# Will this change to a Trainium2 kernel pass its check?

The kernel runs 3 model parts in a row (qformer, siglip, santa) on the 8 cores of one Trainium2 chip. It is written with Tile and Bass and kept as a source tree under src/, which a build step joins into one file. The check builds it, runs it in the instruction-level simulator with the race detector on, and compares the outputs with a reference. The source before the change passes.

## The change

~~~diff
--- a/src/santa/layer.py
+++ b/src/santa/layer.py
@@ -12,18 +12,18 @@
     return gate
 def columns(kit, plan, wires, pack, received):
     with section(kit, "santa_project") as s:
-        turned = attention.turn_keys(s, plan, (2, 3, 4, 5), (0, 1, 6, 7))
+        joined = project.join(s, plan, 6)
+        project.start(s, plan)
+        turned = attention.turn_keys(s, plan, (0, 1, 2), (0, 1, 7))
         keys = attention.keep_keys(s, plan, turned, "act")
-        joined = project.join(s, plan, 4)
-        pace(s, 6, 3)
-        project.start(s, plan)
+        pace(s, 5, 3)
         arrived = project.arrive(s, plan, pack, received)
         s.wait("pe", joined)
         sent = project.project(s, plan, arrived)
         s.keep([sent], plan.sent)
-        s.banks(keys, 0, 1, 6, 7)
+        s.banks(keys, 0, 1, 7)
         s.banks([sent], 2, 3)
-        s.banks([joined], 4)
+        s.banks([joined], 6)
         s.rest(received, plan.hT, plan.w, plan.b, plan.k, plan.kT, pack.cols)
         s.rest(kit.consts.eye, kit.consts.ones)
     wires.post("qkv", [scatter(plan.received[:, :, :], plan.sent[:, :], "R (S b) n -> S b R n")])
@@ -32,16 +32,18 @@
     with section(kit, "santa_attention") as s:
         s.gate(delay=LEAVE)
         attention.start_scores(s, plan)
-        pace(s, 5, 0)
+        turned = attention.turn_keys(s, plan, (3, 4, 5), (0, 1, 7))
+        keys = attention.keep_keys(s, plan, turned, "act")
+        pace(s, 3, 2)
         *ready, values = attention.spread(s, plan)
         warm(s, 2, 0)
-        scored = attention.scores(s, plan, ready)
+        scored = attention.scores(s, plan, [*ready, *keys])
         exps, last, mixed = attention.attend(s, plan, scored, values)
         s.keep([mixed], plan.mix)
-        s.banks([mixed], 0, 3, 4)
+        s.banks([mixed], 0, 1, 3, 4)
         s.banks([exps[1]], 5, 6)
         s.banks([last], 7)
-        s.rest(plan.received, plan.q, plan.k_row, plan.kT, plan.v, plan.p, plan.pT, plan.own, plan.far)
+        s.rest(plan.received, plan.q, plan.k, plan.k_row, plan.kT, plan.v, plan.p, plan.pT, plan.own, plan.far)
         s.rest(*plan.soft.tensors, kit.consts.eye)
     wires.post("mix", [gather(plan.all_mix[:, :, :], plan.mix[:, :], ROWS)])
 def finish(kit, plan, wires, x):
--- a/src/santa/loads.py
+++ b/src/santa/loads.py
@@ -2,13 +2,14 @@
 from src.santa import config as c
 def source(kit, plan):
     ins = kit.ins
+    tiles = [ins["santa_" + name].rearrange("(k p) n -> k (p n)", p=128) for name in ("w_k", "w_v")]
+    spots = [plan.w_kv[i * c.TILES : (i + 1) * c.TILES, :] for i in range(2)]
+    yield "w_kv of santa", plan.w_kv, [*zip(spots, tiles)]
+    yield "w_q of santa", plan.w, [(plan.w[:, :, 0 : c.COLS], ins["santa_w_q"].rearrange("(k p) n -> p k n", p=128))]
     k, v = (ins[f"santa_{name}_past"][:, 0, :, :] for name in "kv")
     yield "k of santa", plan.k, [(plan.k[:, :, :, :], k.rearrange("(m i) (p j) e -> (i p) m j e", i=2, j=5))]
     pairs, rest = v[:, 0:256, :].rearrange("b (p j) e -> p b j e", j=2), v[:, 256:320, :].rearrange("b s e -> s b e")
     yield "v of santa", plan.v, [(plan.v[:, :, 0:2, :], pairs), (plan.v[0:64, :, 2, :], rest)]
-    tiles = [ins["santa_" + name].rearrange("(k p) n -> k (p n)", p=128) for name in ("w_k", "w_v")]
-    yield "w_kv of santa", plan.w_kv, [(plan.w_kv[:, i, :], tile) for i, tile in enumerate(tiles)]
-    yield "w_q of santa", plan.w, [(plan.w[:, :, 0 : c.COLS], ins["santa_w_q"].rearrange("(k p) n -> p k n", p=128))]
     yield by_rows("w_o of santa", plan.w_o, ins["santa_w_o"])
 def late_vectors(kit, pack):
     for name in ("g_a", "b_a"):
--- a/src/santa/plan.py
+++ b/src/santa/plan.py
@@ -7,7 +7,6 @@
         lay = kit.line_up
         for name, tensor in {
             **lay("a4", {"t_w": bf(128, c.TILES, c.COLS + 2 * c.THIN)}),
-            **lay("a2", {"w_kv": bf(c.TILES, 2, 128 * c.THIN)}),
             **lay("a3", {"t_k": bf(128, 6, 5, 128), "t_v": bf(128, c.BLOCK, 3, 128)}),
             **lay("act", {"t_kT": bf(128, c.BLOCK, c.KEYS), "t_w_o": bf(128, c.TILES, c.COLS)}),
             **lay("kv", {"t_hT": bf(128, c.TILES, c.ROWS), "t_q": bf(128, c.BLOCK, 32), "k_row": bf(c.BLOCK, 128)}),
@@ -24,6 +23,7 @@
                 },
                 at=22080,
             ),
+            **lay("out", {"w_kv": bf(2 * c.TILES, 128 * c.THIN)}),
             **lay("out", {"t_all_y2": bf(c.ROWS, 8, c.COLS)}),
         }.items():
             setattr(self, name.removeprefix("t_"), tensor)
--- a/src/santa/project.py
+++ b/src/santa/project.py
@@ -4,11 +4,11 @@
     out, n = s.kit.f32(2)[: c.ROWS, : c.COLS + 2 * c.THIN], c.ROWS
     s.op("pe", (), s.kit.pe.matmul, out, s.kit.consts.ones[:, :n], plan.b[:, :], start=True, stop=False)
 def turn_kv(s, plan, bank):
-    spots = s.kit.bf16(bank)[:, : 2 * c.THIN * c.TILES].rearrange("p (i n k) -> p i n k", i=2, n=c.THIN)
-    return flips(s, [(spots[:, i, n, :], plan.w_kv[:, i, n :: c.THIN]) for i in range(2) for n in range(c.THIN)])
+    spots = s.kit.bf16(bank)[:, : 2 * c.THIN * c.TILES].rearrange("p (n i) -> p n i", n=c.THIN)
+    return flips(s, [(spots[:, n, :], plan.w_kv[:, n :: c.THIN]) for n in range(c.THIN)])
 def join(s, plan, bank):
-    turned = s.kit.bf16(bank)[:, : 2 * c.THIN * c.TILES].rearrange("p (n k) -> p k n", k=c.TILES)
-    return copy(s, "dve", plan.w[:, :, c.COLS :], turned)
+    turned = s.kit.bf16(bank)[:, : 2 * c.THIN * c.TILES].rearrange("p (n i k) -> p k i n", i=2, k=c.TILES)
+    return copy(s, "dve", plan.w[:, :, c.COLS :].rearrange("p k (i n) -> p k i n", i=2), turned)
 def arrive(s, plan, pack, received):
     grouped = received[:, 0:6, :].rearrange("p R (k r) -> p k R r", k=c.ONCE_TILES)
     marks = []
--- a/src/siglip/layer.py
+++ b/src/siglip/layer.py
@@ -1,7 +1,6 @@
 from src.common.exchange import gather, scatter
 from src.common.matmul import pace, preload, touch
 from src.common.order import LEAVE, section
-from src.santa import attention as keys_ahead
 from src.santa import config as after
 from src.santa import project
 from src.siglip import attention, close, fold, mlp
@@ -27,7 +26,7 @@
     wires.post("mix3", [scatter(plan.all_a[:, :, :], plan.mix_a[:, :, :], "R p S n -> S p R n"), thin])
 def feed_forward(kit, plan, wires, stream, all_y0):
     rows, sums, banks = (5, 6, 7), (3, 4, 2), (6, 7, 0, 1, 5)
-    stream.batch("v of santa", kit.lines.opened + 1)
+    stream.batch("w_q of santa", kit.lines.opened + 1)
     with section(kit, "siglip_feed_forward") as s:
         s.gate(delay=LEAVE)
         preload(s, kit.ACT.Gelu_apprx_tanh)
@@ -56,29 +55,26 @@
         s.rest(kit.consts.eye, kit.consts.power, kit.consts.eye4, kit.consts.ones, kit.consts.ones4, kit.consts.zeros)
     wires.post("parts3", [scatter(plan.parts[:, :], plan.part[:, :], "R (S r) n -> S (R r) n")])
 def hand_over(kit, plan, wires, stream, next_plan, gate):
-    stream.batch("w_q of santa", gate)
+    stream.batch("k of santa", gate)
     with section(kit, "siglip_fold") as s:
         preload(s, kit.ACT.Exp)
-        turned = keys_ahead.turn_keys(s, next_plan, (0, 1), (6, 7))
-        pace(s, 6, 0)
+        weights = project.turn_kv(s, next_plan, 6)
+        pace(s, 8, 0)
         summed, rows = fold.rows(s, plan, (3, 4, 2))
         s.keep(summed[2:], plan.parts)
-        pace(s, 2, 1)
-        s.wait("pe", *rows)
-        weights = project.turn_kv(s, next_plan, 4)
-        pace(s, 2, 1)
-        keys = keys_ahead.keep_keys(s, next_plan, turned, "act")
+        pace(s, 10, 1)
         done = fold.hand_over(s, plan, 5, after.EPS, rows)
         s.keep([done], plan.xn3T)
         s.keep(rows, plan.y1)
-        s.banks(rows, 3, 2)
-        s.banks([*rows, weights], 4)
+        s.banks(rows, 3, 2, 4)
+        s.banks([weights], 6)
         s.banks([done], 5)
-        s.banks(keys, 6, 7)
-        s.rest(plan.y1, plan.wide, next_plan.k, next_plan.kT, next_plan.w_kv, *plan.stats.tensors[:4])
+        s.rest(plan.y1, plan.wide, next_plan.w_kv, *plan.stats.tensors[:4])
         s.rest(kit.consts.fold, kit.consts.eye, kit.consts.power)
     wires.post("xn3", [gather(plan.all_xn3T[:, :, :], plan.xn3T[:, :], "R p n -> S p R n")])
+    stream.batch("v of santa", kit.lines.opened + 1)
     with section(kit, "siglip_widen") as s:
+        s.gate(delay=LEAVE)
         s.keep([fold.widen(s, plan)], plan.y1_wide, plan.y1)
     wires.post("cols3", [scatter(plan.x2_cols[:, :], plan.y1_wide[:, :], "R r (S n) -> S (R r) n")])
 def rows_out(kit, plan, wires):
~~~

## Review

The change moves key turning between sections, re-lays w_kv and reorders the loads. What do the sections santa_project and santa_attention in src/santa/layer.py hold before the change?

~~~text
$ cat -n src/santa/layer.py | sed -n '1,80p'
1	from src.common.exchange import gather, scatter
2	from src.common.matmul import pace, touch, warm
3	from src.common.order import LEAVE, section
4	from src.santa import attention, close, project
5	from src.santa.plan import distances
6	ROWS = "R p n -> S p R n"
7	def prepare(kit, plan):
8	    with section(kit, "santa_prepare") as s:
9	        gate = s.gate(delay=LEAVE)
10	        s.keep([s.op("pool", (), kit.pool.memset, plan.q[:, :, :], 0.0)], plan.q)
11	        distances(s, plan)
12	    return gate
13	def columns(kit, plan, wires, pack, received):
14	    with section(kit, "santa_project") as s:
15	        turned = attention.turn_keys(s, plan, (2, 3, 4, 5), (0, 1, 6, 7))
16	        keys = attention.keep_keys(s, plan, turned, "act")
17	        joined = project.join(s, plan, 4)
18	        pace(s, 6, 3)
19	        project.start(s, plan)
20	        arrived = project.arrive(s, plan, pack, received)
21	        s.wait("pe", joined)
22	        sent = project.project(s, plan, arrived)
23	        s.keep([sent], plan.sent)
24	        s.banks(keys, 0, 1, 6, 7)
25	        s.banks([sent], 2, 3)
26	        s.banks([joined], 4)
27	        s.rest(received, plan.hT, plan.w, plan.b, plan.k, plan.kT, pack.cols)
28	        s.rest(kit.consts.eye, kit.consts.ones)
29	    wires.post("qkv", [scatter(plan.received[:, :, :], plan.sent[:, :], "R (S b) n -> S b R n")])
30	def attend(kit, plan, wires, stream):
31	    stream.batch("w_o of santa", kit.lines.opened + 1)
32	    with section(kit, "santa_attention") as s:
33	        s.gate(delay=LEAVE)
34	        attention.start_scores(s, plan)
35	        pace(s, 5, 0)
36	        *ready, values = attention.spread(s, plan)
37	        warm(s, 2, 0)
38	        scored = attention.scores(s, plan, ready)
39	        exps, last, mixed = attention.attend(s, plan, scored, values)
40	        s.keep([mixed], plan.mix)
41	        s.banks([mixed], 0, 3, 4)
42	        s.banks([exps[1]], 5, 6)
43	        s.banks([last], 7)
44	        s.rest(plan.received, plan.q, plan.k_row, plan.kT, plan.v, plan.p, plan.pT, plan.own, plan.far)
45	        s.rest(*plan.soft.tensors, kit.consts.eye)
46	    wires.post("mix", [gather(plan.all_mix[:, :, :], plan.mix[:, :], ROWS)])
47	def finish(kit, plan, wires, x):
48	    with section(kit, "santa_close") as s:
49	        warm(s, 2, 2)
50	        close.residual(s, plan, x)
51	        touch(s, 2, plan.w_o[:, 15, :])
52	        pace(s, 8, 2)
53	        done = close.project(s, plan)
54	        s.keep([done], plan.y2)
55	        s.banks([done], 1, 2)
56	        s.rest(x, plan.all_mix, plan.w_o, plan.b_o, kit.consts.eye, kit.consts.ones)
57	    wires.to_first("y2", lambda rank: [(plan.all_y2[:, rank, :], plan.y2[:, :])])
58	def output(kit, plan):
59	    kit.sp.dma_start(kit.outs[2][:, :].rearrange("p (R n) -> p R n", R=8), plan.all_y2[:, :, :])
~~~

The lines showed santa_project with four key groups turned in banks 0, 1, 6, 7, and santa_attention with banks 0, 3, 4 closed on mixed, 5, 6 on exps[1] and 7 on last. Which banks, engines and marks do the turn_keys, keep_keys, start_scores, spread, scores and attend steps use?

~~~text
$ cat -n src/santa/attention.py | sed -n '1,80p'
1	from src.common.matmul import chain, copy, flips, warm
2	from src.common.softmax import expo, inverse, peak, share
3	from src.santa import config as c
4	LAST = slice(0, c.KEYS - 256)
5	NEW = slice(64, 64 + c.BLOCK)
6	def turn_keys(s, plan, pairs, banks):
7	    turned = []
8	    for m, number in zip(pairs, banks):
9	        bank = s.kit.bf16(number)[:, : 5 * 128]
10	        done = flips(s, [(bank[:, j * 128 : (j + 1) * 128], plan.k[:, m, j, :]) for j in range(5)])
11	        turned.append((m, bank.rearrange("p (j i n) -> p i n j", j=5, i=2), done))
12	    return turned
13	def keep_keys(s, plan, turned, engine):
14	    marks = []
15	    for m, bank, done in turned:
16	        for i in range(2):
17	            out = plan.kT[:, 2 * m + i, : c.PAST].rearrange("p (n j) -> p n j", j=5)
18	            mark = copy(s, engine, out, bank[:, i, :, :], [done])
19	        marks.append(mark)
20	    return marks
21	def spread(s, plan):
22	    kit, thin = s.kit, c.THIN
23	    part = lambda at: plan.received[:, :, c.COLS + at : c.COLS + at + thin]
24	    row = copy(s, "act", plan.k_row[:, :].rearrange("p (R n) -> p R n", R=8), part(0))
25	    values = part(thin).unsqueeze(1).to_broadcast([c.BLOCK, c.BLOCK, 8, thin])
26	    v_out = copy(s, "act", plan.v[NEW, :, 2, :].rearrange("p b (R n) -> p b R n", R=8), values)
27	    heads = kit.bf16(3)[:, : c.HEADS * c.BLOCK]
28	    own = [plan.received[:, g // 2, g % 2 * 128 : g % 2 * 128 + 128] for g in range(c.HEADS)]
29	    flipped = flips(s, [(heads[:, g * c.BLOCK : (g + 1) * c.BLOCK], query) for g, query in enumerate(own)])
30	    turned = kit.bf16(4)[:, : c.BLOCK]
31	    key = flips(s, [(turned, plan.k_row[:, :])], [row])
32	    by_pair = heads.rearrange("p (g m i) -> p i m g", g=c.HEADS, i=2)
33	    for i in range(2):
34	        q_out = copy(s, "dve", plan.q[:, i::2, 16 * i : 16 * i + 16], by_pair[:, i, :, :], [flipped], scale=c.SCALE)
35	    k_out = copy(s, "dve", plan.kT[:, :, c.PAST :], turned.unsqueeze(1).to_broadcast([128, c.BLOCK, c.BLOCK]), [key])
36	    return q_out, k_out, v_out
37	def regions(kit):
38	    return [kit.f32((5, 6)[m // 4])[m % 4 * 32 : m % 4 * 32 + 32, : c.KEYS] for m in range(6)]
39	def start_scores(s, plan):
40	    for m, out in enumerate(regions(s.kit)):
41	        chain(s, out, [(plan.own[:, :], plan.far[:, m, :])], stop=False)
42	def scores(s, plan, spread_marks):
43	    kit, marks = s.kit, []
44	    s.wait("pe", *spread_marks)
45	    for m, out in enumerate(regions(kit)):
46	        marks.append(chain(s, out, [(plan.q[:, b, :], plan.kT[:, b, :]) for b in (2 * m, 2 * m + 1)], start=False))
47	    return marks[3], marks[5]
48	def attend(s, plan, scored, values):
49	    kit, soft = s.kit, plan.soft
50	    turned = kit.bf16(7)[:, : 3 * 192].rearrange("p (j n) -> p j n", j=3)
51	    parts = ((0, slice(0, 128)), (1, slice(0, 64)))
52	    at = [kit.f32((5, 6)[n])[rows, : c.KEYS] for n, rows in parts]
53	    warm(s, 3, 0)
54	    tops = [peak(s, soft, slice(n, n + 1), at[n], [scored[n]], rows) for n, rows in parts]
55	    exps = [expo(s, soft, n, plan.p[rows, n, :], at[n], [tops[n]], rows=rows) for n, rows in parts]
56	    for n, rows in parts:
57	        p = plan.p[rows, n, :]
58	        done = inverse(s, soft, slice(n, n + 1), [exps[n]], rows)
59	        shared = share(s, "dve", soft, n, p, [done], rows)
60	        cols = slice(128 * n, 128 * n + rows.stop)
61	        moves = [(turned[:, j, cols], p[:, j:256:2]) for j in range(2)]
62	        flipped = flips(s, [*moves, (turned[LAST, 2, cols], p[:, 256 : c.KEYS])], [shared])
63	    warm(s, 2, 0)
64	    first = copy(s, "dve", plan.pT[:, 0:2, :], turned[:, 0:2, :], [flipped])
65	    last = copy(s, "dve", plan.pT[LAST, 2, :], turned[LAST, 2, :])
66	    out = kit.f32(0)[:, : 12 * 16]
67	    s.wait("pe", last, values)
68	    for b in range(c.BLOCK):
69	        cols = slice(16 * b, 16 * b + 16)
70	        for j, rows in ((0, slice(0, 128)), (1, slice(0, 128)), (2, LAST)):
71	            ins = kit.pe.matmul(out[:, cols], plan.v[rows, b, j, :], plan.pT[rows, j, cols], start=j == 0, stop=j == 2)
72	    mixed = s.mark("pe", ins)
73	    return exps, last, copy(s, "dve", plan.mix[:, :], out, [mixed])
~~~

The lines showed turn_keys flipping five blocks per bank, keep_keys copying on the named engine, spread using banks 3 and 4, and the attend step writing bank 0 and bank 7. A call of warm with arguments 2 and 0 sits between spread and scores while bank 0 now holds key group 3. Which PSUM banks, if any, do the bodies of warm, pace, flips, copy and chain write, and do they read or take marks?

~~~text
$ cat -n src/common/matmul.py | sed -n '1,80p'
1	from concourse import mybir
2	ALU = mybir.AluOpType
3	ACT = mybir.ActivationFunctionType
4	def chain(s, out, pairs, after=(), start=True, stop=True, each=None):
5	    s.wait("pe", *after)
6	    last = len(pairs) - 1
7	    for i, (lhs_t, rhs) in enumerate(pairs):
8	        if each:
9	            s.wait("pe", each[i])
10	        ins = s.kit.pe.matmul(out, lhs_t, rhs, start=start and i == 0, stop=stop and i == last)
11	    return s.mark("pe", ins)
12	def flips(s, moves, after=(), base=0):
13	    s.wait("pe", *after)
14	    for out, in_ in moves:
15	        rows = slice(base, base + in_.shape[0])
16	        ins = s.kit.pe.transpose(out, in_, s.kit.consts.eye[rows, rows])
17	    return s.mark("pe", ins)
18	def columns(s, bank, pieces, out):
19	    kit = s.kit
20	    for col, first, row in pieces:
21	        spot = kit.f32(bank)[first : first + row.shape[1], col : col + 1]
22	        ins = kit.pe.matmul(spot, row, kit.consts.ones[:, 0:1], start=True, stop=True)
23	    made = s.mark("pe", ins)
24	    return lambda engine: copy(s, engine, out[:, :], kit.f32(bank)[:, : out.shape[1]], [made])
25	def add_col(s, engine, out, in_, col, after=(), scale=None):
26	    if engine == "act":
27	        return s.op("act", after, s.kit.act.activation, out, in_, ACT.Identity, bias=col)
28	    call = s.engines[engine].tensor_scalar
29	    if scale is None:
30	        return s.op(engine, after, call, out, in_, col, None, ALU.add)
31	    return s.op(engine, after, call, out, in_, col, scale, ALU.add, ALU.mult)
32	def preload(s, func, after=()):
33	    consts = s.kit.consts
34	    mark = s.op("act", after, s.kit.act.activation, consts.spill[:, :], consts.zeros[:, 0:1], func)
35	    s.keep([mark], consts.spill)
36	    if s.kit.fixed:
37	        s.keep([mark], consts.zeros)
38	    return mark
39	def warm(s, n, bank):
40	    zeros = s.kit.consts.zeros
41	    for _ in range(n):
42	        ins = s.kit.pe.matmul(s.kit.f32(bank), zeros[:, :128], zeros[:, :], start=True, stop=True)
43	    mark = s.mark("pe", ins)
44	    s.keep([mark], zeros)
45	    return mark
46	def touch(s, bank, weights):
47	    zeros, n = s.kit.consts.zeros, weights.shape[1]
48	    return chain(s, s.kit.f32(bank)[:, :n], [(zeros[:, :128], weights)])
49	PAUSE = 300
50	def pace(s, rounds, bank):
51	    kit, zeros = s.kit, s.kit.consts.zeros
52	    if s.count.get("pe"):
53	        s.wait("pe", ("pe", s.count["pe"]))
54	    kit.pe.nop(cycle_cnt=1)
55	    for k in range(rounds):
56	        ins = kit.pe.matmul(kit.f32(bank), zeros[:, :128], zeros[:, :], start=True, stop=True)
57	        if k < rounds - 1:
58	            kit.pe.nop(cycle_cnt=PAUSE)
59	    paced = s.mark("pe", ins)
60	    s.banks([paced], bank)
61	    s.keep([paced], zeros)
62	    return paced
63	def affine_col(s, engine, out, in_, gain, bias, after=()):
64	    if engine == "act":
65	        return s.op("act", after, s.kit.act.activation, out, in_, ACT.Identity, bias=bias, scale=gain)
66	    return s.op(engine, after, s.engines[engine].tensor_scalar, out, in_, gain, bias, ALU.mult, ALU.add)
67	def copy(s, engine, out, in_, after=(), scale=None):
68	    if scale is not None and engine != "act":
69	        return s.op(engine, after, s.engines[engine].tensor_scalar, out, in_, scale, None, ALU.mult)
70	    if engine == "act":
71	        return s.op("act", after, s.kit.act.activation, out, in_, ACT.Copy, scale=1.0 if scale is None else scale)
72	    return s.op(engine, after, s.engines[engine].tensor_copy, out, in_)
~~~

The lines showed warm writing the whole of its PSUM bank on PE, pace waiting for the PE count and then declaring its bank. Warm on bank 0 follows the key flip of spread, which waits on the row copy of the act engine queued behind keep_keys, so that order depends on Section. How do wait, gate, keep, banks and rest order one section against another?

~~~text
$ cat -n src/common/order.py | sed -n '1,80p'
1	from contextlib import contextmanager
2	ENGINES = ("pe", "act", "dve", "pool")
3	RING = 8
4	LEAVE = 2400
5	VECTORS = 3
6	class Lines:
7	    def __init__(self, tc):
8	        names = [*ENGINES, *(f"load{k}" for k in range(RING)), *(f"vec{k}" for k in range(VECTORS))]
9	        self.semaphores = {name: tc.alloc_semaphore(name) for name in names}
10	        self.gate, self.opened = tc.alloc_semaphore("gate"), 0
11	def whole(tensor):
12	    return tensor[tuple(slice(None) for _ in tensor.shape)]
13	class Section:
14	    def __init__(self, kit, lines, done):
15	        self.kit, self.lines, self.done = kit, lines, done
16	        self.count, self.reached, self.first, self.fixed = {}, {}, None, {}
17	        self.engines = {"pe": kit.pe, "act": kit.act, "dve": kit.dve, "pool": kit.pool, "sp": kit.sp}
18	    def mark(self, line, ins, by=1):
19	        ins.then_inc(self.lines[line], by)
20	        self.count[line] = self.count.get(line, 0) + by
21	        self.first = self.first or (line, self.count[line])
22	        return line, self.count[line]
23	    def wait(self, engine, *marks):
24	        for mark in marks:
25	            line, n = mark
26	            if self.reached.get((engine, line), 0) < n:
27	                self.engines[engine].wait_ge(self.lines[line], n)
28	                self.reached[engine, line] = n
29	    def op(self, engine, after, call, *args, **kwargs):
30	        self.wait(engine, *after)
31	        return self.mark(engine, call(*args, **kwargs))
32	    def gate(self, *marks, delay=0):
33	        self.wait("pool", *marks)
34	        lines = self.kit.lines
35	        self.kit.pool.nop(**({"cycle_cnt": delay} if delay else {})).then_inc(lines.gate, 1)
36	        lines.opened += 1
37	        return lines.opened
38	    def keep(self, marks, *tensors):
39	        for t in tensors:
40	            if id(t) in self.kit.fixed:
41	                self.fixed[id(t)] = t
42	        for line, n in marks:
43	            more = [whole(t) for t in tensors if id(t) not in self.fixed]
44	            self.done.setdefault((self.lines[line], n), []).extend(more)
45	    def rest(self, *tensors):
46	        self.keep([*self.count.items()], *tensors)
47	    def banks(self, marks, *numbers):
48	        self.keep(marks, *(self.kit.arena.banks[k] for k in numbers))
49	@contextmanager
50	def section(kit, name):
51	    done = {}
52	    with kit.tc.tile_critical(name=name, done=done):
53	        s = Section(kit, kit.lines.semaphores, done)
54	        yield s
55	        s.rest()
56	        if s.fixed:
57	            line, n = s.first
58	            done.setdefault((s.lines[line], n), []).extend(whole(t) for t in s.fixed.values())
~~~

Those lines showed section counts starting at zero each time and done entries keyed by semaphore and count. The change moves w_kv from zone a2 to zone out, on the plan line ahead of all_y2. Which tensors does the santa plan place in each zone and at which offsets?

~~~text
$ cat -n src/santa/plan.py | sed -n '1,60p'
1	from src.common.arena import BF16, F32
2	from src.common.softmax import Soft
3	from src.santa import config as c
4	class Plan:
5	    def __init__(self, kit, vec_at):
6	        bf = lambda *shape: (list(shape), BF16)
7	        lay = kit.line_up
8	        for name, tensor in {
9	            **lay("a4", {"t_w": bf(128, c.TILES, c.COLS + 2 * c.THIN)}),
10	            **lay("a2", {"w_kv": bf(c.TILES, 2, 128 * c.THIN)}),
11	            **lay("a3", {"t_k": bf(128, 6, 5, 128), "t_v": bf(128, c.BLOCK, 3, 128)}),
12	            **lay("act", {"t_kT": bf(128, c.BLOCK, c.KEYS), "t_w_o": bf(128, c.TILES, c.COLS)}),
13	            **lay("kv", {"t_hT": bf(128, c.TILES, c.ROWS), "t_q": bf(128, c.BLOCK, 32), "k_row": bf(c.BLOCK, 128)}),
14	            **lay("row", {"t_p": bf(128, 2, c.KEYS), "t_pT": bf(128, 3, c.BLOCK * c.HEADS)}),
15	            **lay("row", {"far": bf(2, 6, c.KEYS)}, at=7168),
16	            **lay(
17	                "wire",
18	                {
19	                    "t_sent": bf(c.ROWS, c.COLS + 2 * c.THIN),
20	                    "received": bf(c.BLOCK, 8, c.COLS + 2 * c.THIN),
21	                    "t_mix": bf(128, c.HEADS * c.BLOCK),
22	                    "t_all_mix": bf(128, 8, c.HEADS * c.BLOCK),
23	                    "t_y2": bf(c.ROWS, c.COLS),
24	                },
25	                at=22080,
26	            ),
27	            **lay("out", {"t_all_y2": bf(c.ROWS, 8, c.COLS)}),
28	        }.items():
29	            setattr(self, name.removeprefix("t_"), tensor)
30	        rows = {"t_b": bf(1, c.COLS + 2 * c.THIN), "t_b_o": bf(1, c.COLS)}
31	        rows |= {"own": bf(2, 32), "own32": ([2, 32], F32)}
32	        self.b, self.b_o, self.own, self.own32 = lay("vec", rows, vec_at).values()
33	        self.soft = Soft(kit, "sa", "vec", vec_at + 2048, 128, 2)
34	    def posts(self, before):
35	        return {
36	            "y1": [before.all_y1[:, :, :, :]],
37	            "qkv": [self.received[:, :, :]],
38	            "mix": [self.all_mix[:, :, :]],
39	            "y2": [self.all_y2[:, :, :]],
40	        }
41	def constants(s, plan):
42	    pool = s.kit.pool
43	    own = plan.own32[:, :].rearrange("p (j g) -> p j g", j=2)
44	    blank = s.op("pool", (), pool.memset, own, 0.0)
45	    select = {"out": own, "in_": own, "compare_op": s.kit.ALU.not_equal, "fill": 1.0, "base": 0}
46	    made = s.op("pool", [blank], pool.affine_select, **select, pattern=[[-1, 2], [0, 16]], channel_multiplier=1)
47	    done = s.op("pool", [made], pool.tensor_copy, plan.own[:, :], plan.own32[:, :])
48	    s.keep([done], plan.own, plan.own32)
49	def distances(s, plan):
50	    pool, new = s.kit.pool, plan.far[:, :, c.PAST :]
51	    s.op("pool", (), pool.memset, plan.far[:, :, : c.PAST], 0.0)
52	    blank = s.op("pool", (), pool.memset, new, c.FAR)
53	    select = {"out": new, "in_": new, "compare_op": s.kit.ALU.not_equal, "fill": 0.0, "base": 0}
54	    select |= {"pattern": [[2, 6], [-1, c.BLOCK]], "channel_multiplier": 1}
55	    s.keep([s.op("pool", [blank], pool.affine_select, **select)], plan.far)
~~~

How do the arena zones place tensors in bytes, and does line_up count offsets afresh on each call for the same zone?

~~~text
$ cat -n src/common/arena.py | sed -n '1,60p'
1	from concourse import mybir
2	BF16, F32 = mybir.dt.bfloat16, mybir.dt.float32
3	ZONES = {
4	    "const": 5120,
5	    "vec": 26624,
6	    "act": 21760,
7	    "a0": 22528,
8	    "a1": 22528,
9	    "a2": 26880,
10	    "a3": 18432,
11	    "a4": 9216,
12	    "kv": 7168,
13	    "row": 11264,
14	    "wire": 33792,
15	    "out": 4096,
16	}
17	BANKS = ((0, 1), (2,), (3,), (4, 5), (6, 7))
18	class Arena:
19	    def __init__(self, nc, slab):
20	        self.nc, self.base, self.at = nc, slab, {}
21	        offset = 0
22	        for name, size in ZONES.items():
23	            self.at[name] = (offset, size)
24	            offset += size
25	        self.size = offset
26	        self.banks = {}
27	        for group in BANKS:
28	            name = "bank" + "".join(map(str, group))
29	            self.banks |= dict.fromkeys(group, nc.alloc_psum_tensor(name, [128, 512 * len(group)], F32))
30	    @staticmethod
31	    def total():
32	        return sum(ZONES.values())
33	    def place(self, name, zone, at, shape, dtype=BF16):
34	        start, size = self.at[zone]
35	        need = mybir.dt.size(dtype)
36	        for n in shape[1:]:
37	            need *= n
38	        assert at % 32 == 0 and at + need <= size, (name, zone, at, need, size)
39	        return self.nc.alloc_sbuf_tensor_at(name, list(shape), dtype, offset=self.base + start + at)
40	    def line_up(self, zone, items, at=0):
41	        placed = {}
42	        for name, (shape, dtype) in items.items():
43	            placed[name] = self.place(name, zone, at, shape, dtype)
44	            need = mybir.dt.size(dtype)
45	            for n in shape[1:]:
46	                need *= n
47	            at += (need + 31) // 32 * 32
48	        return placed
49	    def f32(self, bank):
50	        first = next(group[0] for group in BANKS if bank in group)
51	        return self.banks[bank][:, (bank - first) * 512 : (bank - first + 1) * 512]
52	    def bf16(self, bank):
53	        return self.f32(bank).bitcast(BF16)
54	    def wide(self, bank):
55	        assert any(len(group) == 2 and group[0] == bank for group in BANKS)
56	        return self.banks[bank][:, :]
~~~

Those lines showed zone out at 4096 bytes, and all_y2 sharing zone out with the moved w_kv, so the other tenants matter. Which plan lines place tensors in zone out, which lines place all_y1 and all_y0, and which lines use those names?

~~~text
$ grep -rnE 'all_y1|all_y2|all_y0|"out", \{|"out",$|w_kv' src
src/schedule.py:52:        siglip.feed_forward(kit, two, wires, stream, one.all_y0)
src/schedule.py:81:        blank = s.op("pool", [built], kit.pool.memset, three.all_y2[:, :, :], 0.0)
src/schedule.py:82:        s.keep([blank], three.all_y2)
src/qformer/layer.py:179:    wires.post("y0", [gather(plan.all_y0[:, :, :], plan.y0[:, :], "R (t r) n -> S (R r) t n", t=2)])
src/qformer/layer.py:181:    wires.store_on_first(kit.outs[0][:, :].rearrange("(t p) n -> p t n", t=2), plan.all_y0[:, :, :])
src/qformer/plan.py:78:                "all_y0": bf(128, 2, c.DIM),
src/santa/layer.py:57:    wires.to_first("y2", lambda rank: [(plan.all_y2[:, rank, :], plan.y2[:, :])])
src/santa/layer.py:59:    kit.sp.dma_start(kit.outs[2][:, :].rearrange("p (R n) -> p R n", R=8), plan.all_y2[:, :, :])
src/santa/project.py:8:    return flips(s, [(spots[:, i, n, :], plan.w_kv[:, i, n :: c.THIN]) for i in range(2) for n in range(c.THIN)])
src/santa/plan.py:10:            **lay("a2", {"w_kv": bf(c.TILES, 2, 128 * c.THIN)}),
src/santa/plan.py:27:            **lay("out", {"t_all_y2": bf(c.ROWS, 8, c.COLS)}),
src/santa/plan.py:36:            "y1": [before.all_y1[:, :, :, :]],
src/santa/plan.py:39:            "y2": [self.all_y2[:, :, :]],
src/santa/loads.py:10:    yield "w_kv of santa", plan.w_kv, [(plan.w_kv[:, i, :], tile) for i, tile in enumerate(tiles)]
src/siglip/layer.py:28:def feed_forward(kit, plan, wires, stream, all_y0):
src/siglip/layer.py:34:        picked = close.pick(s, plan, all_y0)
src/siglip/layer.py:55:        s.rest(plan.w_down_a, plan.w_down_b, all_y0, plan.x, plan.b_o, plan.b_down, plan.pack.cols, *plan.stats.tensors)
src/siglip/layer.py:78:        s.rest(plan.y1, plan.wide, next_plan.k, next_plan.kT, next_plan.w_kv, *plan.stats.tensors[:4])
src/siglip/layer.py:86:    wires.to_first("y1", lambda rank: [(plan.all_y1[t, rank, :, :], plan.y1[halves[t], :]) for t in range(2)])
src/siglip/layer.py:88:    wires.store_on_first(kit.outs[1][:, :], plan.all_y1[:, :, :, :].rearrange("t R r n -> (t R r) n"))
src/siglip/close.py:7:def pick(s, plan, all_y0):
src/siglip/close.py:8:    return copy(s, "dve", plan.x[:, :], all_y0[:, ds(s.kit.half["dve"], 1), :].squeeze(1))
src/siglip/plan.py:34:        self.all_y1 = kit.nc.dram_tensor("all_y1", [2, 8, 16, c.DIM], BF16)
src/siglip/plan.py:48:            "y0": [before.all_y0[:, :, :]],
~~~

How does Exchange post, wait and close, and which semaphores does it use for posts such as y2 and y1?

~~~text
$ cat -n src/common/exchange.py | sed -n '1,80p'
1	from concourse import mybir
2	from concourse.libnrt import PhysicalAddress, get_dma_mask_from_physical, logical_to_physical_core_id
3	from src.common.mesh import CORES
4	GROUP = [list(range(CORES))]
5	NODE = 128
6	class Exchange:
7	    def __init__(self, kit, posts):
8	        self.kit, self.posts = kit, posts
9	        shared = [ap for aps in posts.values() for ap in aps]
10	        self.context = kit.tc.collective(replica_groups=GROUP, shared_outs=shared, sems=len(posts))
11	        self.cc = self.context.__enter__()
12	        self.slots = dict(zip(posts, self.cc.sems, strict=True))
13	    def post(self, name, sends):
14	        total = 0
15	        for kind, dst, src, pattern, sizes in sends:
16	            form = {kind: pattern, "sizes": sizes}
17	            total += self.cc.remote_dma_broadcast_einops(dst, src, remote_sem=self.slots[name], **form)
18	        self.cc.wait_inc(self.slots[name], total, acquire=list(self.posts[name]))
19	    def swap(self, name, sends):
20	        for arm in self.kit.tc.SwitchCoreId([mybir.EngineType.Pool], n=NODE):
21	            route = self.route(arm.logical, arm.logical ^ 1)
22	            for dst, src in sends:
23	                self.cc.remote_dma(dst, src, remote_sem=self.slots[name], **route)
24	            total = len(sends) * engines(route)
25	        self.cc.wait_inc(self.slots[name], total, acquire=list(self.posts[name]))
26	    def to_first(self, name, sends):
27	        slot = self.slots[name]
28	        for arm in self.kit.tc.SwitchCoreId([mybir.EngineType.Pool], n=NODE):
29	            rank = arm.logical % CORES
30	            for dst, src in sends(rank):
31	                self.cc.remote_dma(dst, src, remote_sem=slot, **self.route(arm.logical, arm.logical - rank))
32	            if rank == 0:
33	                total = sum(len(sends(r)) * engines(self.route(r, 0)) for r in range(CORES))
34	                self.cc.wait_inc(slot, total, acquire=list(self.posts[name]))
35	    def store_on_first(self, dst, src):
36	        for arm in self.kit.tc.SwitchCoreId([mybir.EngineType.SP], n=NODE):
37	            if arm.logical % CORES == 0:
38	                self.kit.sp.dma_start(dst, src)
39	    @staticmethod
40	    def route(here, there):
41	        source, target = logical_to_physical_core_id(here), logical_to_physical_core_id(there)
42	        address = PhysicalAddress.from_phys(target)
43	        mask = get_dma_mask_from_physical(source, target)
44	        return {"pid": address.pnc, "routing_id": address.rid, "dma_engine_mask": mask}
45	    def close(self):
46	        self.context.__exit__(None, None, None)
47	def engines(route):
48	    return bin(route["dma_engine_mask"]).count("1")
49	def gather(dst, src, pattern, **sizes):
50	    return "repeat", dst, src, pattern, sizes
51	def scatter(dst, src, pattern, **sizes):
52	    return "rearrange", dst, src, pattern, sizes
~~~

The lines so far showed a decisive point: src/schedule.py line 81 zeroes all_y2, and src/santa/layer.py line 59 stores all_y2 on each core, while to_first writes it on the first core. With w_kv at the same bytes, the zero fill is overwritten where w_kv lies. Which library lines detect a read of unwritten SBUF, or of bytes since written through another tensor?

~~~text
$ grep -rnE 'uninitiali[sz]ed (read|SBUF|memory)|read.{0,30}(unwritten|uninit|stale)|last writer|another tensor('"'"'s| wrote)|owner(ship)?_(map|check)|stale (read|tensor)' lib/concourse
(library or docs, not printed)
~~~

The grep pointed to lib/concourse/bass_interp_rust.pyi line 462, where a setting, on by default, makes reads of unwritten bytes or of bytes of another tensor an error. What exactly do the lines around it say about which reads are checked?

~~~text
$ cat -n lib/concourse/bass_interp_rust.pyi | sed -n '440,490p'
(library or docs, not printed)
~~~

The stub showed that, with the setting at its default, reading unwritten bytes or those of another tensor raises; santa.output reads all_y2 on each core. What are ROWS, COLS, TILES and THIN, so that the bytes of w_kv and of all_y2 in zone out can be compared?

~~~text
$ cat -n src/santa/config.py | sed -n '1,40p'
1	DIM = 2048
2	TILES = DIM // 128
3	ONCE_TILES = 9
4	ROWS = 96
5	BLOCK = ROWS // 8
6	HEADS = 16
7	HEAD = 128
8	OWN = 2
9	COLS = OWN * HEAD
10	THIN = 16
11	PAST = 320
12	KEYS = PAST + BLOCK
13	SCALE = 0.088388348
14	EPS = 1e-5
15	FAR = -(2.0**100)
~~~

What do the steps of src/santa/project.py wait on and write, with the key turning now behind start on PE?

~~~text
$ cat -n src/santa/project.py | sed -n '1,50p'
1	from src.common.matmul import affine_col, chain, copy, flips
2	from src.santa import config as c
3	def start(s, plan):
4	    out, n = s.kit.f32(2)[: c.ROWS, : c.COLS + 2 * c.THIN], c.ROWS
5	    s.op("pe", (), s.kit.pe.matmul, out, s.kit.consts.ones[:, :n], plan.b[:, :], start=True, stop=False)
6	def turn_kv(s, plan, bank):
7	    spots = s.kit.bf16(bank)[:, : 2 * c.THIN * c.TILES].rearrange("p (i n k) -> p i n k", i=2, n=c.THIN)
8	    return flips(s, [(spots[:, i, n, :], plan.w_kv[:, i, n :: c.THIN]) for i in range(2) for n in range(c.THIN)])
9	def join(s, plan, bank):
10	    turned = s.kit.bf16(bank)[:, : 2 * c.THIN * c.TILES].rearrange("p (n k) -> p k n", k=c.TILES)
11	    return copy(s, "dve", plan.w[:, :, c.COLS :], turned)
12	def arrive(s, plan, pack, received):
13	    grouped = received[:, 0:6, :].rearrange("p R (k r) -> p k R r", k=c.ONCE_TILES)
14	    marks = []
15	    for t in range(c.TILES):
16	        out = plan.hT[:, t, :].rearrange("p (R r) -> p R r", r=16)
17	        cols = pack.col("g_a of santa", t), pack.col("b_a of santa", t)
18	        engine = ("dve", "act")[t % 2 and t != 13]
19	        marks.append(affine_col(s, engine, out, grouped[:, t % c.ONCE_TILES, :, :], *cols))
20	    return marks
21	def project(s, plan, arrived):
22	    out = s.kit.f32(2)[: c.ROWS, : c.COLS + 2 * c.THIN]
23	    pairs = [(plan.hT[:, t, :], plan.w[:, t, :]) for t in range(c.TILES)]
24	    done = chain(s, out, pairs, start=False, each=arrived)
25	    return copy(s, "dve", plan.sent[:, :], out, [done])
~~~

config.py gives ROWS 96 and COLS 256, so all_y2 fills 8*256*2 = 4096 bytes on 96 partitions and w_kv 128*16*2 = 4096 bytes on partitions 0 to 31 of the same zone. Does the final store raise?

## Verdict

1. The change moves w_kv from zone a2 to offset 0 of zone out, where all_y2 lies; both are 4096 bytes long, w_kv on partitions 0 to 31.
2. Before, src/schedule.py line 81 zeroed all_y2 on each core. A grep for all_y2 shows one other writer, to_first (src/santa/layer.py line 57), which targets the first core. santa.output (line 59) stores all of all_y2 without a rank switch.
3. Now the w_kv load overwrites the zeros on partitions 0 to 31. On the first core the sends of y2 rewrite the bytes. On cores 1 to 7 nothing rewrites them. The tracker, with its setting at the default (bass_interp_rust.pyi line 462), raises on a read of another tensor's bytes, so the store likely stops as a bad read. This weighs most.
4. Bank 0: warm in santa_attention overwrites key group 3, but the key flip before it waits for the row copy, which follows keep_keys on act. Closed.
5. Scores wait for the new key marks before bank 7 is reused; rest now lists plan.k. Closed.
6. The w_kv layout: flips give n, i, k and join reads p k i n, the former order. Closed.

Forecast: bad read.

## The check

~~~text
tile_stack_qformer_siglip_santa.py: 40 modules, 1878 lines
E   concourse.bass_interp.WorkerFailure: Worker process crashed during simulation: 2 (exit code 1), 3 (exit code 1), 4 (exit code 1), 5 (exit code 1), 6 (exit code 1), 7 (exit code 1), 8 (exit code 1)
E   Worker 2 raised RuntimeError: Attempt to read data for sbuf tensor timed_kernel/t_all_y2_246 (id: 157) accessed memory that's potentially conflicting with
E     - timed_kernel/w_kv_245 (debug: Some(OpDebugInfo(OpDebugInfoData { op_name: None, tensorizer_id: None, filename: Some("tile_stack_qformer_siglip_santa.py"), lineno: Some(61), bass_funcname: Some("common_arena__Arena.place"), kernel_name: Some("test_tile_stack_qformer_siglip_santa:timed_kernel"), 
E    [len(self.mem_ids) = 164]
E   caused by RuntimeError: in instruction I-3144: OpDebugInfo(OpDebugInfoData { op_name: None, tensorizer_id: None, filename: Some("tile_stack_qformer_siglip_santa.py"), lineno: Some(1545), bass_funcname: Some("santa_layer__output"), kernel_name: Some("test_tile_stack_qformer_siglip_santa:timed_kernel"), 
E   (The other workers' errors are in this exception's `raised`, and on stderr.)
1 failed
~~~

## Finding the cause

The run raised on workers 2 to 8: the store in santa.output read bytes of all_y2 last written through w_kv. The plan lines give kT 12*332*2 = 7968 and w_o 16*256*2 = 8192 bytes of the 21760 in zone act, leaving 5600. Which siglip tiles lie in zone act?

~~~text
$ cat -n src/siglip/plan.py | sed -n '1,55p'
1	from src.common.arena import BF16, F32
2	from src.common.norm import Stats
3	from src.common.softmax import Soft
4	from src.common.vectors import Pack
5	from src.siglip import config as c
6	class Plan:
7	    def __init__(self, kit, vec_at):
8	        bf = lambda *shape: (list(shape), BF16)
9	        lay = kit.line_up
10	        for name, tensor in {
11	            **lay("a4", {f"w_{n}": bf(128, c.TILES, c.COLS) for n in "qkv"}),
12	            **lay("a2", {"s_w_o": bf(128, 8, c.DIM), "w_thin": bf(128, c.DIM)}),
13	            **lay("a1", {"s_w_up": bf(128, c.TILES, c.HIDDEN)}),
14	            **lay("a0", {"w_down_a": bf(128, c.EARLY_DOWN, c.DIM), "w_down_b": bf(128, c.HIDDEN_TILES - c.EARLY_DOWN, c.DIM)}),
15	            **lay(
16	                "act",
17	                {
18	                    "hT": bf(128, c.TILES, c.POSITIONS),
19	                    "s_q": bf(c.HEAD, c.HEADS, c.POSITIONS),
20	                    "s_k": bf(c.HEAD, c.HEADS, c.POSITIONS),
21	                    "s_v": bf(128, 2, 3 * c.HEAD),
22	                    "s_p": bf(128, 4, c.POSITIONS),
23	                    "s_pT": bf(128, c.HEADS, 2, c.POSITIONS),
24	                },
25	            ),
26	            **lay("kv", {"s_xn": bf(128, c.DIM), "hmT": bf(128, c.TILES, c.HALF), "s_hid": bf(128, c.HIDDEN_TILES, c.HALF)}),
27	            **lay("row", {"x": bf(128, c.ONCE), "x1": bf(128, c.DIM), "wide": bf(16, c.DIM)}),
28	            **lay("wire", {"s_mix_a": bf(128, 8, c.HALF), "s_mix_b": bf(c.THIN, 8, c.HALF), "s_all_a": bf(128, 8, c.HALF),
29	                           "s_all_b": bf(128, c.HALF), "s_part": bf(128, c.DIM), "s_parts": bf(128, c.DIM)}, at=22080),
30	            **lay("wire", {"xn3T": bf(128, 16 * c.TILES), "all_xn3T": bf(128, 8, 16 * c.TILES), "x2_cols": bf(128, 256),
31	                           "y1_wide": bf(16, 2048), "y1": bf(32, c.DIM)}),
32	        }.items():
33	            setattr(self, name.removeprefix("s_"), tensor)
34	        self.all_y1 = kit.nc.dram_tensor("all_y1", [2, 8, 16, c.DIM], BF16)
35	        self.pack = Pack(kit, "pack", vec_at, c.PACKED, c.WIDE)
36	        at = vec_at + Pack.size(sum(c.PACKED.values()), sum(c.WIDE.values()))
37	        vectors = {"s_b_o": bf(1, c.DIM), "s_b_down": bf(1, c.DIM)}
38	        self.b_o, self.b_down = lay("vec", vectors, at).values()
39	        at += 2 * 2 * c.DIM
40	        self.soft = Soft(kit, "ss", "vec", at, 128, 4)
41	        self.stats = Stats(kit, "sn", "vec", at + Soft.size(4), 128, 6)
42	        self.end = at + Soft.size(4) + Stats.size(6)
43	    def w_down(self, m):
44	        tile = self.w_down_a[:, m, :] if m < c.EARLY_DOWN else self.w_down_b[:, m - c.EARLY_DOWN, :]
45	        return tile[: c.hidden(m), :]
46	    def posts(self, before):
47	        return {
48	            "y0": [before.all_y0[:, :, :]],
49	            "mix3": [self.all_a[:, :, :], self.all_b[:, :]],
50	            "parts3": [self.parts[:, :]],
51	            "xn3": [self.all_xn3T[:, :, :]],
52	            "cols3": [self.x2_cols[:, :]],
53	        }
~~~

Zone act also had qformer tenants at offset 12288 and elsewhere. Which qformer tiles lie in zone act?

~~~text
$ cat -n src/qformer/plan.py | sed -n '1,80p'
1	from src.common.arena import BF16, F32
2	from src.common.norm import Stats
3	from src.common.softmax import Soft
4	from src.qformer import config as c
5	class Plan:
6	    def __init__(self, kit):
7	        bf = lambda *shape: (list(shape), BF16)
8	        lay = kit.line_up
9	        for name, tensor in lay(
10	            "act",
11	            {
12	                "xs": bf(128, 2, c.DIM),
13	                "x": bf(128, c.DIM),
14	                "xqT": bf(128, c.TILES, c.HALF),
15	                "w_q": bf(128, c.TILES, c.COLS),
16	                "w_k": bf(128, c.TILES, c.COLS),
17	                "w_v": bf(128, c.TILES, c.COLS),
18	                "xsT": bf(128, c.TILES, c.POSITIONS),
19	                "q_a": bf(128, c.HALF),
20	                "q_b": bf(64, c.HALF),
21	                "k_a": bf(128, c.POSITIONS),
22	                "k_b": bf(64, c.POSITIONS),
23	                "v": bf(128, 2, c.COLS),
24	                "p": bf(128, c.HEADS, c.POSITIONS),
25	                "pT": bf(128, c.HEADS * 2, c.HALF),
26	            },
27	        ).items():
28	            setattr(self, name, tensor)
29	        wide = {f"cp{h}": bf(128, c.SOURCE) for h in range(c.HEADS)} | {f"cpT{h}": bf(128, 8, c.HALF) for h in range(c.HEADS)}
30	        wide = list(lay("act", wide, at=3 * c.DIM * 2).values())
31	        self.cp, self.cpT = wide[: c.HEADS], wide[c.HEADS :]
32	        self.mem = kit.place("mem", "a0", 0, [128, 4, c.SOURCE_DIM])
33	        after = {"memT": bf(128, c.SOURCE_TILES, c.OWN), "w_2": bf(128, c.SOURCE_TILES, 128), "v_2": bf(128, c.OWN)}
34	        self.memT, self.w_2, self.v_2 = lay("a1", after).values()
35	        self.w_ck, self.w_cv, self.w_o, self.w_co = lay(
36	            "a2",
37	            {
38	                "w_ck": bf(128, c.SOURCE_TILES, c.COLS),
39	                "w_cv": bf(128, c.SOURCE_TILES, c.COLS),
40	                "w_o": bf(128, c.TILES, c.DIM),
41	                "w_co": bf(128, c.TILES, c.DIM),
42	            },
43	        ).values()
44	        self.w_up, self.w_down = lay("a3", {"w_up": bf(128, c.TILES, c.HIDDEN), "w_down": bf(128, c.TILES, c.DIM)}).values()
45	        self.ck_a, self.ck_b, self.cv = lay(
46	            "kv", {"ck_a": bf(128, 2, c.OWN), "ck_b": bf(64, 2, c.OWN), "cv": bf(128, 8, c.COLS)}
47	        ).values()
48	        self.w_cq, self.mixT, self.xn, self.x1T, self.x2T, self.hid, self.cq_a, self.cq_b = lay(
49	            "row",
50	            {
51	                "w_cq": bf(128, c.TILES, c.COLS),
52	                "mixT": bf(128, c.TILES, c.HALF),
53	                "xn": bf(128, c.DIM),
54	                "x1T": bf(128, c.TILES, c.HALF),
55	                "x2T": bf(128, c.TILES, c.HALF),
56	                "hid": bf(128, c.TILES, c.HALF),
57	                "cq_a": bf(128, c.HALF),
58	                "cq_b": bf(64, c.HALF),
59	            },
60	        ).values()
61	        self.rows, self.wide = lay("act", {"rows0": ([32, c.DIM], F32), "wide0": bf(32, c.DIM)}, at=12288).values()
62	        self.wire(kit)
63	        self.vectors(kit)
64	    def wire(self, kit):
65	        bf = lambda *shape: (list(shape), BF16)
66	        placed = kit.line_up(
67	            "wire",
68	            {
69	                "mix1": bf(128, c.COLS),
70	                "all1": bf(128, 8, c.COLS),
71	                "mix2": bf(128, c.COLS),
72	                "all2": bf(128, 8, c.COLS),
73	                "part": bf(128, c.DIM),
74	                "parts": bf(128, c.DIM),
75	                "xn0T": bf(128, 32 * c.TILES),
76	                "all_xn0T": bf(128, 8, 32 * c.TILES),
77	                "y0": bf(32, c.DIM),
78	                "all_y0": bf(128, 2, c.DIM),
79	            },
80	        )
~~~

What do lines 5 to 30 of the changed plan hold now?

~~~text
$ cat -n src/santa/plan.py | sed -n '1,32p'
1	from src.common.arena import BF16, F32
2	from src.common.softmax import Soft
3	from src.santa import config as c
4	class Plan:
5	    def __init__(self, kit, vec_at):
6	        bf = lambda *shape: (list(shape), BF16)
7	        lay = kit.line_up
8	        for name, tensor in {
9	            **lay("a4", {"t_w": bf(128, c.TILES, c.COLS + 2 * c.THIN)}),
10	            **lay("a3", {"t_k": bf(128, 6, 5, 128), "t_v": bf(128, c.BLOCK, 3, 128)}),
11	            **lay("act", {"t_kT": bf(128, c.BLOCK, c.KEYS), "t_w_o": bf(128, c.TILES, c.COLS)}),
12	            **lay("kv", {"t_hT": bf(128, c.TILES, c.ROWS), "t_q": bf(128, c.BLOCK, 32), "k_row": bf(c.BLOCK, 128)}),
13	            **lay("row", {"t_p": bf(128, 2, c.KEYS), "t_pT": bf(128, 3, c.BLOCK * c.HEADS)}),
14	            **lay("row", {"far": bf(2, 6, c.KEYS)}, at=7168),
15	            **lay(
16	                "wire",
17	                {
18	                    "t_sent": bf(c.ROWS, c.COLS + 2 * c.THIN),
19	                    "received": bf(c.BLOCK, 8, c.COLS + 2 * c.THIN),
20	                    "t_mix": bf(128, c.HEADS * c.BLOCK),
21	                    "t_all_mix": bf(128, 8, c.HEADS * c.BLOCK),
22	                    "t_y2": bf(c.ROWS, c.COLS),
23	                },
24	                at=22080,
25	            ),
26	            **lay("out", {"w_kv": bf(2 * c.TILES, 128 * c.THIN)}),
27	            **lay("out", {"t_all_y2": bf(c.ROWS, 8, c.COLS)}),
28	        }.items():
29	            setattr(self, name.removeprefix("t_"), tensor)
30	        rows = {"t_b": bf(1, c.COLS + 2 * c.THIN), "t_b_o": bf(1, c.COLS)}
31	        rows |= {"own": bf(2, 32), "own32": ([2, 32], F32)}
32	        self.b, self.b_o, self.own, self.own32 = lay("vec", rows, vec_at).values()
~~~

The room of 5600 bytes in zone act would serve if the earlier tenants of those bytes are finished before the feed_forward loads. Which lines of src/qformer/layer.py release rows, wide and the other act tiles?

~~~text
$ grep -rnE 'plan\.(rows|wide)\b|s\.rest\(|s\.keep\(' src/qformer
src/qformer/layer.py:24:        s.keep(mixed, plan.mix1)
src/qformer/layer.py:27:        s.keep([marks[2]], plan.xs, plan.x, plan.xqT, plan.xsT, plan.w_q, plan.w_k, plan.w_v)
src/qformer/layer.py:28:        s.keep([marks[2]], plan.q_a, plan.q_b, plan.k_a, plan.k_b)
src/qformer/layer.py:29:        s.keep([marks[2]], plan.v, plan.p, plan.pT)
src/qformer/layer.py:30:        s.rest(plan.cols_self, *plan.soft.tensors, consts.eye, consts.ones)
src/qformer/layer.py:47:        s.keep([started], plan.x, plan.b_o, kit.consts.eye, kit.consts.ones)
src/qformer/layer.py:48:        s.rest(plan.mem, plan.memT, plan.w_ck, plan.w_o, kit.consts.zeros)
src/qformer/layer.py:64:        s.keep(keys, plan.ck_a)
src/qformer/layer.py:65:        s.keep(third[:1], plan.ck_b)
src/qformer/layer.py:66:        s.keep(third[1:], plan.v_2)
src/qformer/layer.py:69:        s.keep([normed[2], normed[5]], plan.x1T)
src/qformer/layer.py:73:        s.keep(picked, plan.all1)
src/qformer/layer.py:74:        s.rest(plan.mixT, plan.xn, plan.w_o, plan.w_ck, plan.w_cv, plan.w_2, plan.memT)
src/qformer/layer.py:75:        s.rest(plan.cols_a, *plan.stats.tensors, kit.consts.eye, kit.consts.power)
src/qformer/layer.py:101:        s.keep([back, *out], plan.cv)
src/qformer/layer.py:108:            s.keep(turned[h], plan.cpT[h])
src/qformer/layer.py:109:        s.keep(scored[1:2], plan.cq_a, plan.ck_a)
src/qformer/layer.py:110:        s.keep(scored[2:], plan.cq_b, plan.ck_b)
src/qformer/layer.py:111:        s.rest(*plan.cp, *plan.soft.tensors, kit.consts.eye)
src/qformer/layer.py:112:        s.rest(plan.x1T, plan.w_cq, plan.cols_a, plan.v_2, plan.w_cv, plan.memT)
src/qformer/layer.py:119:        s.keep(mixed, plan.mix2)
src/qformer/layer.py:122:        s.keep([marks[2]], plan.cv, *plan.cpT)
src/qformer/layer.py:123:        s.rest(plan.cols_a)
src/qformer/layer.py:137:        s.keep(picked, plan.all2)
src/qformer/layer.py:139:        s.keep(projected, plan.w_co)
src/qformer/layer.py:150:        s.keep(out, plan.part)
src/qformer/layer.py:154:        s.rest(plan.x1T, plan.x2T, plan.mixT, plan.xn, plan.w_up, plan.w_down, plan.hid, plan.b_co, plan.b_down)
src/qformer/layer.py:155:        s.rest(pack.cols, plan.cols_c, *plan.stats.tensors, consts.eye, consts.power, consts.eye4, consts.ones, consts.ones4)
src/qformer/layer.py:166:        s.keep(summed[1:], plan.parts)
src/qformer/layer.py:169:        s.keep(rows, plan.y0)
src/qformer/layer.py:170:        s.keep([done], plan.xn0T)
src/qformer/layer.py:172:        s.rest(plan.rows, plan.wide, plan.y0, plan.g_m, plan.b_m, *plan.stats.tensors[:4])
src/qformer/layer.py:173:        s.rest(consts.fold, consts.eye, consts.power)
src/qformer/fold.py:12:        s.op("dve", (), call, plan.rows[:, at], chunks[i], stats.mv[:, 0:1], plan.g_m[:, at], alu.subtract, alu.mult)
src/qformer/fold.py:16:        after, out, in_ = [centred[i], root], plan.y0[:, at], plan.rows[:, at]
src/qformer/fold.py:25:    return turn_once(s, stats, root, plan.wide[:, :], plan.y0[:, :], bank, plan.xn0T, columns)
src/qformer/scalars.py:13:    s.keep([done], plan.b_q, plan.b_k, plan.b_v)
src/qformer/scalars.py:20:        s.keep([done], plan.g_a, plan.b_a, *rows, plan.cols_a)
src/qformer/scalars.py:25:    s.keep([done], plan.g_c, plan.b_c, plan.cols_c)
~~~

The lines showed hT, q, k, v, p and pT as siglip's tiles in zone act, releases of qformer's act tiles on lines 27 to 29, 47, 108, 111, 122 and 172 of its layer, and no tile of zone act in the posts of siglip and santa. After kT and w_o, w_kv would take bytes 16160 to 20256. Does the move end the bad read?

Workers 2 to 8 raised in santa.output: the DMA there reads all_y2, but bytes of it were last written through w_kv. src/schedule.py line 81 zeroes all_y2 on each core at the start. The change placed w_kv at offset 0 of zone out (src/santa/plan.py line 26), the same 4096 bytes per partition on partitions 0 to 31, and its load in feed_forward overwrote the zeros. On the first core the sends of to_first later rewrite all_y2; on the other seven cores nothing does, while the store takes the whole tensor. Moving w_kv behind kT (7968 bytes) and w_o (8192 bytes) in zone act gives it bytes 16160 to 20256 of 21760. The earlier tenants there are released before the feed_forward loads, so the early load is kept.

~~~diff
--- a/src/santa/plan.py
+++ b/src/santa/plan.py
@@ -8,7 +8,14 @@
         for name, tensor in {
             **lay("a4", {"t_w": bf(128, c.TILES, c.COLS + 2 * c.THIN)}),
             **lay("a3", {"t_k": bf(128, 6, 5, 128), "t_v": bf(128, c.BLOCK, 3, 128)}),
-            **lay("act", {"t_kT": bf(128, c.BLOCK, c.KEYS), "t_w_o": bf(128, c.TILES, c.COLS)}),
+            **lay(
+                "act",
+                {
+                    "t_kT": bf(128, c.BLOCK, c.KEYS),
+                    "t_w_o": bf(128, c.TILES, c.COLS),
+                    "w_kv": bf(2 * c.TILES, 128 * c.THIN),
+                },
+            ),
             **lay("kv", {"t_hT": bf(128, c.TILES, c.ROWS), "t_q": bf(128, c.BLOCK, 32), "k_row": bf(c.BLOCK, 128)}),
             **lay("row", {"t_p": bf(128, 2, c.KEYS), "t_pT": bf(128, 3, c.BLOCK * c.HEADS)}),
             **lay("row", {"far": bf(2, 6, c.KEYS)}, at=7168),
@@ -23,7 +30,6 @@
                 },
                 at=22080,
             ),
-            **lay("out", {"w_kv": bf(2 * c.TILES, 128 * c.THIN)}),
             **lay("out", {"t_all_y2": bf(c.ROWS, 8, c.COLS)}),
         }.items():
             setattr(self, name.removeprefix("t_"), tensor)
~~~

The check should pass: all_y2 keeps its zeros on cores 1 to 7, and w_kv shares no bytes with kT or w_o. The likeliest remaining failure is an order on the collective that was not read.

~~~text
tile_stack_qformer_siglip_santa.py: 40 modules, 1884 lines
Relative error of output 0 in the simulator: 4.840e-03
Relative error of output 1 in the simulator: 5.902e-03
Relative error of output 2 in the simulator: 6.665e-03
1 passed
~~~

The fix was run again with one part left out at a time (lines of the changed kernel):
- src/santa/plan.py:11: needed; without it: E   AttributeError: 'santa_plan__Plan' object has no attribute 'w_kv'
- src/santa/plan.py:26: needed; without it: E   concourse.bass_interp.WorkerFailure: Worker process crashed during simulation: 2 (exit code 1), 3 (exit code 1), 4 (exit code 1), 5 (exit code 1), 6 (exit code 1), 7 (exit code 1), 8 (exit code 1)

## Why

The change placed w_kv at offset 0 of zone out, where all_y2 also starts (src/santa/plan.py). Line 81 of src/schedule.py zeroes all_y2; the later w_kv load overwrote those zeros on partitions 0 to 31. The sends of to_first rewrite all_y2 on the first core alone, while santa.output stores the whole of it on each core. Workers 2 to 8 crashed; worker 2's message names santa_layer__output, t_all_y2 and w_kv as the conflicting tensor. With w_kv behind kT and w_o in zone act, the check passed; with the part at src/santa/plan.py:26 left out, so that w_kv lay in zone out again, the same seven workers crashed.

In these runs, the check failed where w_kv shared bytes with the zeroed all_y2 and passed where it lay in zone a2 or act.

Read before the verdict: src/santa/layer.py:1-80, src/santa/attention.py:1-80, src/common/matmul.py:1-80, src/common/order.py:1-80, src/santa/plan.py:1-60, src/common/arena.py:1-60, src/common/exchange.py:1-80, lib/concourse/bass_interp_rust.pyi:440-490, src/santa/config.py:1-40, src/santa/project.py:1-50.
